# Will this change to a Trainium2 kernel pass its check?

The kernel runs 3 model parts in a row (siglip, confl, internlm) on the 8 cores of one Trainium2 chip. It is written with Tile and Bass and kept as a source tree under src/, which a build step joins into one file. The check builds it, runs it in the instruction-level simulator with the race detector on, and compares the outputs with a reference. The source before the change passes.

## The change

~~~diff
--- /dev/null
+++ b/src/common/gains.py
@@ -0,0 +1,28 @@
+from concourse import mybir
+ALU = mybir.AluOpType
+NORMS = (("siglip_{}_m", 9), ("confl_{}_f1", 8), ("confl_{}_a", 8), ("confl_{}_c", 8), ("confl_{}_f2", 8))
+FIRST = (0, 9, 17, 25, 33)
+M, F1, A, C, F2 = range(5)
+def load(eng, a, s, ins):
+    for (name, k), lo in zip(NORMS, FIRST):
+        for letter, tile in (("g", "gcol"), ("b", "bcol")):
+            eng.dma_start(out=a[tile][:, lo : lo + k], in_=ins[name.format(letter)].rearrange("(p c) -> p c", c=k)).then_inc(s.norm_in, 16)
+def keep(nc, a, s):
+    nc.vector.wait_ge(s.norm_in, 160)
+    nc.vector.tensor_copy(a["gain"][:, :], a["gcol"][:, :])
+def bias(nc, a, s, norm, ps, w, parts, done=True):
+    t, k, lo = nc.tensor, NORMS[norm][1], FIRST[norm]
+    t.wait_ge(s.norm_in, 160)
+    for j, rows in parts:
+        for c in range(k):
+            x = t.matmul(ps[0:rows, j : j + 1], w(c, j), a["bcol"][:, lo + c : lo + c + 1], start=c == 0, stop=c == k - 1, skip_group_check=True)
+    done and x.then_inc(s.nb_pe, 1)
+def add(nc, s, norm, cols, ps):
+    nc.vector.wait_ge(s.nb_pe, norm + 1)
+    nc.vector.tensor_tensor(cols, ps, cols, ALU.add).then_inc(s.nb_dve, 1)
+def scale(nc, a, s, norm, out, w):
+    for c in range(NORMS[norm][1]):
+        g = a["gain"][:, FIRST[norm] + c : FIRST[norm] + c + 1]
+        x = nc.vector.tensor_scalar(out(c), w(c), g, None, ALU.mult)
+    x.then_inc(s.ns_dve, 1)
+
--- a/src/common/own.py
+++ b/src/common/own.py
@@ -8,6 +8,8 @@
 DIRECT = ((0, 3, 4), (0, 2, 3, 4, 5))
 HALVED = (2, 5)
 def place(a, h, k, W):
+    if k < 0:
+        return a.f32(h, W)
     return a.f32(BANK + h, W) if k in DIRECT[h] else a["xown"][:, h, 0:W]
 def ones(a, h, k):
     return (a["selh"], a["selgh"]) if k in DIRECT[h] and k in HALVED else (a["sel"], a["selg"])
@@ -55,12 +57,10 @@
     v.wait_ge(s.own_pe[h], 2 * k + 3)
     v.tensor_scalar(tot[:, 2:3], ps[:, 0:1], ps[:, 0:1], ps[:, 1:2], ALU.mult, ALU.subtract)
     return ps[:, 0:1], rsqrt1(v, tot[:, 2:3], a["nw"][:, h, :])
-def normalize(nc, a, s, h, k, W, gain, bias):
-    v, xn, tmp = nc.vector, a[f"xn{h}"][:, 0:W], a[f"tmp{h}"][:, 0:W]
+def normalize(nc, a, s, h, k, W):
     mean, r = moments(nc, a, s, h, k)
-    v.scalar_tensor_tensor(tmp, place(a, h, k, W), mean, gain, ALU.subtract, ALU.mult)
-    v.drain()
-    v.scalar_tensor_tensor(xn, tmp, r, bias, ALU.mult, ALU.add)
+    nc.vector.drain()
+    nc.vector.tensor_scalar(a[f"xn{h}"][:, 0:W], place(a, h, k, W), mean, r, ALU.subtract, ALU.mult)
     turn(nc, a, s, h, W)
 def turn(nc, a, s, h, W):
     v, xn, K = nc.vector, a[f"xn{h}"][:, 0:W], W // 32
--- a/src/common/plan.py
+++ b/src/common/plan.py
@@ -43,7 +43,7 @@
                 ("iP", F, 128, 2, 129), ("iPz", BF, 128, 2, 2, 2, 64), ("idiag", BF, 128, 2, 128), ("iPT", BF, 128, 2, 64, 2, 2), ("mixI", BF, 128, 2, 128), ("y2o", BF, 128, 256),
                 ("rms1", F, 128, 1), ("rms", F, 128, 1), ("rscale", F, 128, 1))
 def weights():
-    yield chain(86272, 94464, ("normS", BF, 128, 2, 288), ("normL", BF, 128, 10, 256))
+    yield chain(86272, 94464, ("normL", BF, 128, 2, 256), ("gcol", BF, 128, 41), ("bcol", BF, 128, 41), ("gain", F, 128, 41))
     yield chain(94880, 128480, ("sw_qkv", BF, 128, 3, 9, 144), ("sw_o", BF, 128, 2, 1152), ("sw_up", BF, 128, 9, 538), ("sw_down", BF, 128, 5, 1152))
     yield chain(94464, 102656, ("v0", BF, 128, 16, 2, 128))
     yield chain(102656, 110848, ("v1", BF, 128, 16, 2, 128))
@@ -54,6 +54,7 @@
     yield chain(144864, 153056, ("iw_o", BF, 128, 16, 256))
     yield chain(175584, SLAB, ("kTc", BF, 128, 128, 128))
     yield chain(191968, 208352, ("rowT", BF, 1, 2048), ("sg_qkv", BF, 128, 3, 9, 144))
+    yield chain(191968, 201664, ("sg_up", BF, 128, 9, 538))
     yield chain(175584, 191968, ("rowC", BF, 1, 4096))
 def tables():
     for part in (constants, owner, exchange, scratch, weights):
--- a/src/common/sems.py
+++ b/src/common/sems.py
@@ -2,8 +2,8 @@
 at_c at_v at_x con_pool con_dve col_act fin fin1 fin2 fin3 pw_in
 vec_in1 vec_in2 vec_in3 qk_pe qk_dve qk_act v_pe
 v_act v_dve res_pe h1_act h1_dve vec_in cst_dve vec_pe vec_dve rot_pe rot_dve
-rot_act tab_pe tab_dve norm_in row_in glu_pe glu_act glu_dve cv_pe cv_dve cv_tr
-cv_act sent sent0 il_rms il_new il_pt norm_in2 y2_pe y2_act kt_pe kt_act il_pe il_dve il_act il_sq fold_dve il_fold
+rot_act tab_pe tab_dve norm_in glu_pe glu_act glu_dve cv_pe cv_dve cv_tr
+cv_act nb_pe nb_dve ns_dve sent sent0 il_rms il_new il_pt norm_in2 y2_pe y2_act kt_pe kt_act il_pe il_dve il_act il_sq fold_dve il_fold
 fold_pe fold_w fold_k hand_pe y_dve""".split()
 HALVES = ["own_pe", "own_dve", "own_act", "res_in"]
 REMOTE = ["gat0", "gat1", "sct00", "sct01", "sct10", "sct11", "conv", "yout0", "yout1", "yout2", "last", "free", "hello", "rms"]
--- a/src/confl/attn.py
+++ b/src/confl/attn.py
@@ -2,7 +2,7 @@
 from src.common.warm import warm
 from src.confl import chain, plan
 from src.confl.config import D, DH, W
-def run(nc, a, s, stream, n, outs, pieces, k0):
+def run(nc, a, s, stream, n, outs, pieces, k0, behind):
     nc.tensor.wait_ge(s.rot_dve, 7)
     rows = lambda hd: slice(64 * hd, 64 * hd + 64)
     q = lambda hd, t: a["qT"][:, hd, t * 128 : t * 128 + 128]
@@ -15,6 +15,7 @@
     fill = lambda: (warm(nc, a, 5, attention.PV[0][0]), nc.tensor.wait_ge(s.rot_act, 4))
     attention.run(nc, a, s, n, q, k, v, mix, lambda hd: 0.0, DH, 64, fill, {0: [rest], 8: half0[0:2], 9: half0[2:4]})
     mlp.down(out(1), {})
+    behind()
     for h in range(2):
         own.seed(nc, a, s, h, k0, W)
     chain.collect(nc, a, s, 0, k0, 1.0, True)
--- a/src/confl/chain.py
+++ b/src/confl/chain.py
@@ -20,13 +20,12 @@
     v.tensor_copy(x[:, 0:W], new)
     v.drain()
     own.rows(nc, a, s, h, x[:, 0:W])
-def norm(a, n):
-    return a["normL"][:, 2 * n, :], a["normL"][:, 2 * n + 1, :]
-def settle(nc, a, s, h, k, n):
+def settle(nc, a, s, h, k):
     own.average(nc, a, s, h, k)
-    own.normalize(nc, a, s, h, k, W, *norm(a, n))
+    own.normalize(nc, a, s, h, k, W)
 def final(nc, a, s, h, k):
-    v, x, tmp, (gain, bias) = nc.vector, own.place(a, h, k, W), a[f"tmp{h}"][:, 0:W], norm(a, 4)
+    v, x, tmp, gain, bias = nc.vector, own.place(a, h, k, W), a[f"tmp{h}"][:, 0:W], a["normL"][:, 0, :], a["normL"][:, 1, :]
+    v.wait_ge(s.norm_in2, 128)
     mean, r = own.moments(nc, a, s, h, k)
     v.scalar_tensor_tensor(tmp, x, mean, gain, own.ALU.subtract, own.ALU.mult)
     v.drain()
--- a/src/confl/conv.py
+++ b/src/confl/conv.py
@@ -1,5 +1,5 @@
 from concourse import mybir
-from src.common import exchange, mlp, tokens
+from src.common import exchange, gains, mlp, tokens
 from src.common.exchange import ARRIVE
 from src.common.rsqrt import rsqrt
 from src.confl import plan
@@ -9,10 +9,17 @@
 AX = mybir.AxisListType
 GLU = ((0, 1), (2, 3))
 CV = (4, 7, 0, 1)
+def fold(nc, a, s, cols):
+    w = a["cw_pw1"]
+    nc.tensor.wait_ge(s.pw_in, 32)
+    gains.bias(nc, a, s, gains.C, a.f32(7, 2), lambda c, i: w[:, i, c, :], [(i, 128) for i in range(2)])
+    gains.add(nc, s, gains.C, cols, a.f32(7, 2))
+    gains.scale(nc, a, s, gains.C, lambda c: w[:, :, c, :], lambda c: w[:, :, c, :])
 def glu(nc, a, s, stream, h, arrived, vec):
     t, hall, w = nc.tensor, a[f"hall{h}"], a["cw_pw1"]
     t.wait_ge(s.gat[h], ARRIVE * arrived)
-    t.wait_ge(s.pw_in, 32)
+    t.wait_ge(s.ns_dve, gains.C + 1)
+    nc.scalar.wait_ge(s.nb_dve, gains.C + 1)
     for i in (1, 0):
         for c in range(K):
             x = t.matmul(a.f32(GLU[h][i], 256), w[:, i, c, :], tokens.half(hall, c), start=c == 0, stop=c == K - 1)
--- a/src/confl/ff.py
+++ b/src/confl/ff.py
@@ -1,9 +1,21 @@
 from concourse import mybir
-from src.common import mlp
+from src.common import gains, mlp
 from src.confl.config import D, FF, K
 ACT = mybir.ActivationFunctionType
+def fold(nc, a, s, stream, f, norm, bank, load, cols):
+    w = a[f"cw_{f}up"]
+    tiles = w[:, :, :].rearrange("p c (q m) -> p c m q", m=len(FF))
+    nc.tensor.wait_ge(*stream.at(load))
+    gains.bias(nc, a, s, norm, a.f32(bank, 4), lambda c, m: tiles[:, c, m, :], list(enumerate(FF)))
+    def rest():
+        gains.add(nc, s, norm, cols, a.f32(bank, 4))
+        gains.scale(nc, a, s, norm, lambda c: w[:, c, :], lambda c: w[:, c, :])
+    return rest
 def up(nc, a, s, stream, h, f, n, arrived, bias, load, hooks):
     cols = a[f"cw_{f}up"][:, :, :].rearrange("p c (q m) -> p c m q", m=len(FF))
+    norm = {"f1": gains.F1, "f2": gains.F2}[f]
+    nc.tensor.wait_ge(s.ns_dve, norm + 1)
+    nc.scalar.wait_ge(s.nb_dve, norm + 1)
     mlp.up(nc, a, s, h, n, K, lambda c, m: cols[:, c, m, :], FF, ACT.Silu, lambda m: bias[:, m : m + 1], arrived, stream.at(load), hooks)
 def down(nc, a, s, stream, h, f, n, pieces, load, hooks, later=None):
     lhs = lambda m, u: a[f"hid{h}"][:, m, u * 128 : u * 128 + 128]
--- a/src/confl/plan.py
+++ b/src/confl/plan.py
@@ -1,9 +1,9 @@
 from concourse import bass
+from src.common.vectors import spread
 from src.confl.config import TAPS
 (F1UP, F1DOWN, WQ, WK, WV, WO, COS, SIN, B_F1, B_O, PW2, B_PW2, B_F2, F2UP, F2DOWN) = range(20, 35)
 PIDS = 2
 ROW = {"b_f1down": (B_F1, 4), "b_o": (B_O, 5), "b_pw2": (B_PW2, 6), "b_f2down": (B_F2, 7)}
-NORM = ("f1", "a", "c", "f2", "out")
 def vectors(vec, row, ins):
     g = lambda n: ins[f"confl_{n}"]
     for n in ("b_f1up", "b_f2up"):
@@ -37,15 +37,9 @@
     for i in range(2):
         src = rows(ins["confl_w_pw1"], 8)[:, :, bass.ds(pid * 128 + 1024 * i, 128)]
         nc.sync.dma_start(out=a["cw_pw1"][:, i, :, :], in_=src).then_inc(s.pw_in, 16)
-def norm_rows(nc, s, ins, rows):
-    for i, n in enumerate(NORM):
-        for j in range(2):
-            nc.gpsimd.dma_start(out=rows[2 * i + j, :], in_=ins["confl_" + ("g_", "b_")[j] + n]).then_inc(s.row_in, 16)
-def norms(nc, a, s, rows):
-    nc.sync.wait_ge(s.row_in, 160)
-    for g in range(4):
-        src = rows[:, 256 * g : 256 * g + 256].unsqueeze(0).broadcast_to([32, 10, 256])
-        nc.sync.dma_start(out=a["normL"][32 * g : 32 * g + 32, :, :], in_=src).then_inc(s.norm_in2, 16)
+def load_norm(nc, a, s, ins):
+    for i, n in enumerate(("g_out", "b_out")):
+        spread(nc.sync, a["normL"][:, i, :], ins[f"confl_{n}"], s.norm_in2)
 def load_last(eng, a, stream, ins, which):
     name, k = ("f2up", 8) if which == F2UP else ("f2down", 4)
     stream.load(eng, which, a[f"cw_{name}"][:, :, :], rows(ins[f"confl_w_{name}"], k))
--- a/src/confl/qkv.py
+++ b/src/confl/qkv.py
@@ -1,5 +1,5 @@
 from concourse import mybir
-from src.common import mlp, tokens
+from src.common import gains, mlp, tokens
 from src.common.exchange import ARRIVE
 from src.confl import plan
 from src.confl.config import K, SCALE
@@ -8,6 +8,14 @@
 ACC, SWAP, VT = (0, 1, 4), (7, 2), (3, 5)
 ORDER = ((0, 1), (1, 0))
 SWAPPED = (3, 5)
+def fold(nc, a, s, stream, cols):
+    w = a["cw_qkv"]
+    mlp.free(nc, s, 2)
+    for i in range(3):
+        nc.tensor.wait_ge(*stream.at(plan.WQ + i))
+    gains.bias(nc, a, s, gains.A, a.f32(2, 3), lambda c, i: w[:, i, c, :], [(i, 128) for i in range(3)])
+    gains.add(nc, s, gains.A, cols, a.f32(2, 3))
+    gains.scale(nc, a, s, gains.A, lambda c: w[:, :, c, :], lambda c: w[:, :, c, :])
 def project(nc, a, s, stream, h, arrived, vec):
     t, v, hall, w = nc.tensor, nc.vector, a[f"hall{h}"], a["cw_qkv"]
     cols = slice(h * 256, h * 256 + 256)
@@ -29,6 +37,8 @@
         mlp.free(nc, s, SWAP[i])
         t.wait_ge(s.rot_dve, 4 * h + (ORDER[h].index(i) + 1))
         t.matmul(a.f32(SWAP[i], 256), a["swap"][:, :], (a["qraw"], a["kraw"])[i][:, cols], start=True, stop=True).then_inc(s.rot_pe, 1)
+    t.wait_ge(s.ns_dve, gains.A + 1)
+    nc.scalar.wait_ge(s.nb_dve, gains.A + 1)
     t.wait_ge(s.gat[h], ARRIVE * arrived)
     first, second = ORDER[h]
     part(first, 1)
--- a/src/confl/tables.py
+++ b/src/confl/tables.py
@@ -32,5 +32,4 @@
 def loaded(nc, s, stream):
     for i, _ in plan.ROW.values():
         nc.tensor.wait_ge(*stream.at(i))
-    nc.vector.wait_ge(s.norm_in2, 64)
 
--- a/src/prologue.py
+++ b/src/prologue.py
@@ -1,10 +1,10 @@
-from src.common import consts, exchange, vectors
+from src.common import consts, exchange, gains, vectors
 from src.common.exchange import ARRIVE
 from src.confl import plan as cplan
 from src.internlm import plan as iplan
 from src.siglip import entry, qkv
 from src.siglip import plan as splan
-def first(nc, a, s, stream, ins, vs, vc, vt, rows):
+def first(nc, a, s, stream, ins, vs, vc, vt):
     pid = nc.scalar.partition_id()
     entry.load(nc, a, s, ins, pid)
     splan.vectors(vs, ins)
@@ -12,7 +12,6 @@
     splan.load(nc, a, stream, ins)
     consts.make(nc, a, s)
     exchange.prepare(nc, s)
-    cplan.norm_rows(nc, s, ins, rows)
     cplan.vectors(vc, vt, ins)
     iplan.vectors(vc, vt, ins)
     cplan.vectors_pid(vc, ins, pid)
@@ -32,10 +31,10 @@
 def small(nc, a, s, stream, ins):
     for eng in (nc.scalar, nc.gpsimd):
         eng.wait_ge(s.gat[1], ARRIVE)
-    splan.load_norm(nc, a, s, ins)
+    gains.load(nc.gpsimd, a, s, ins)
     splan.load_rows(nc, a, stream, ins)
     cplan.load_rows(nc, a, stream, ins)
-def bulk(nc, a, s, stream, ins, rows, pid):
+def bulk(nc, a, s, stream, ins, pid):
     wait = lambda sem, n: nc.sync.wait_ge(sem, ARRIVE * n)
     keys = lambda *r: iplan.keys(nc.sync, a, stream, ins, range(*r))
     values = lambda *r: iplan.values(nc.sync, a, stream, ins, range(*r))
@@ -48,32 +47,33 @@
     wait(s.sct[1][1], 1)
     keys(0, 1)
     wait(s.gat[1], 2)
-    cplan.norms(nc, a, s, rows)
+    keys(1, 2)
     wait(s.sct[0][1], 2)
-    keys(1, 3)
-    values(2, 3)
+    keys(2, 3)
+    cplan.load(nc, a, stream, ins, cplan.WQ)
     wait(s.sct[1][1], 2)
-    cplan.load(nc, a, stream, ins, cplan.WQ)
     keys(3, 5)
     wait(s.sct[0][1], 3)
-    keys(5, 6)
+    keys(5, 7)
     wait(s.gat[1], 4)
     cplan.load_gated(nc, a, s, ins, pid)
     iplan.weights(nc.sync, a, stream, ins)
     values(0, 2)
+    cplan.load_norm(nc, a, s, ins)
     wait(s.sct[1][1], 4)
-    keys(6, 7)
+    keys(7, 8)
     wait(s.gat[1], 5)
     cplan.load_last(nc.sync, a, stream, ins, cplan.F2UP)
+    values(2, 3)
+    wait(s.conv, 1)
+    cplan.load_last(nc.sync, a, stream, ins, cplan.F2DOWN)
+    wait(s.sct[1][1], 5)
+    iplan.last(nc.sync, a, stream, ins)
+    wait(s.gat[0], 6)
     values(3, 4)
-    wait(s.conv, 1)
-    keys(7, 8)
-    wait(s.sct[1][1], 5)
-    cplan.load_last(nc.sync, a, stream, ins, cplan.F2DOWN)
     wait(s.sct[1][1], 6)
     values(4, 5)
     wait(s.gat[1], 7)
-    iplan.last(nc.sync, a, stream, ins)
     values(5, 8)
 def columns(nc, a, s, vs, vt, vc):
     ps = a.f32(7, vs.w)
--- a/src/schedule.py
+++ b/src/schedule.py
@@ -1,6 +1,6 @@
 from concourse import mybir
 from src import prologue
-from src.common import exchange, mlp, outputs, own, plan, vectors
+from src.common import exchange, gains, mlp, outputs, own, plan, vectors
 from src.common.arena import Arena
 from src.common.exchange import ARRIVE
 from src.common.sems import Sems
@@ -23,48 +23,51 @@
     key = lambda c: keys.chunk(nc, a, s, stream, c, (4, 7))
     got = lambda h, k, factor, seeded=False: chain.collect(nc, a, s, h, k, factor, seeded)
     take = lambda h: chain.handover(nc, a, s, h, 1, 288)
-    go = lambda h, k, n: chain.settle(nc, a, s, h, k, n)
+    go = lambda h, k: chain.settle(nc, a, s, h, k)
     out = lambda h, k: own.launch(nc, a, s, h, k, 256)
     keep = lambda h, k: own.save(nc, a, s, h, k, 256)
     sattn.run(nc, a, s, stream)
     table(nc, a, ACT.Gelu_apprx_tanh, 0)
-    warm(nc, a, 5, 4)
     schain.settle(nc, a, s, 0)
+    gains.add(nc, s, gains.M, S("b_up")[:, 0:5], a.f32(7, 5))
     own.launch(nc, a, s, 0, 0, 288)
     own.save(nc, a, s, 0, 0, 288)
     schain.collect(nc, a, s, 1)
-    warm(nc, a, 4, 4)
+    fold1 = ff.fold(nc, a, s, stream, "f1", gains.F1, 4, cplan.F1UP, C("b_f1up")[:, 0:4])
+    warm(nc, a, 3, 2)
     schain.settle(nc, a, s, 1)
     own.launch(nc, a, s, 1, 0, 288)
     own.save(nc, a, s, 1, 0, 288)
-    warm(nc, a, 7, 4)
-    up_bias = a["vecS"][:, vs.col["b_up"] : vs.col["b_up"] + 4], S("b_up_t")
+    fold1()
+    warm(nc, a, 7, 2)
+    up_bias = S("b_up")[:, 0:5]
     sff.up(nc, a, s, stream, 0, up_bias, {})
     tables.loaded(nc, s, stream)
     tables.expand(nc, a, s, stream, a["taps"])
     cqkv.clear(nc, a, s)
     sff.down(nc, a, s, stream, 0, {})
-    sff.up(nc, a, s, stream, 1, up_bias, {3: lambda: take(0), 4: lambda: go(0, 1, 0)})
+    sff.up(nc, a, s, stream, 1, up_bias, {3: lambda: take(0), 4: lambda: go(0, 1)})
     sff.down(nc, a, s, stream, 1, {1: lambda: out(0, 1)})
     table(nc, a, ACT.Silu, 1)
     tables.turn(nc, a, s)
     warm(nc, a, 3, 4)
     up1 = lambda h, hooks: ff.up(nc, a, s, stream, h, "f1", 10 + 4 * h, 3, C("b_f1up"), cplan.F1UP, hooks)
     down1 = lambda h, hooks: ff.down(nc, a, s, stream, h, "f1", 10 + 4 * h, (24 + 4 * h, 20 + 4 * h, 4), cplan.F1DOWN, hooks)
-    up1(0, {2: lambda: take(1), 3: lambda: go(1, 1, 0)})
+    up1(0, {2: lambda: take(1), 3: lambda: go(1, 1)})
     down1(0, {0: lambda: out(1, 1)})
     nc.tensor.wait_ge(s.tab_dve, 3)
     key(0)
+    cqkv.fold(nc, a, s, stream, C("b_q")[:, 0:3])
     nc.tensor.wait_ge(s.up_act, 14)
-    warm(nc, a, 9, 0)
-    up1(1, {2: lambda: got(0, 2, 0.5), 3: lambda: go(0, 2, 1)})
+    warm(nc, a, 5, 0)
+    up1(1, {2: lambda: got(0, 2, 0.5), 3: lambda: go(0, 2)})
     down1(1, {})
     nc.gpsimd.wait_ge(s.sct[1][1], ARRIVE * 3)
     out(0, 2)
     own.seed(nc, a, s, 1, 2, 256)
     key(1)
     got(1, 2, 0.5, True)
-    go(1, 2, 1)
+    go(1, 2)
     nc.tensor.wait_ge(s.kt_act, 4)
     warm(nc, a, 10, 0)
     cqkv.project(nc, a, s, stream, 0, 4, C1)
@@ -76,14 +79,14 @@
     cqkv.rotate(nc, a, s, 1)
     keep(1, 2)
     outputs.send(nc, s, s.yout0, *((full[0], a[f"y0_{h}"][:, :], h) for h in range(2)))
-    attn.run(nc, a, s, stream, 8, 4, (32, 28, 4), 3)
+    attn.run(nc, a, s, stream, 8, 4, (32, 28, 4), 3, lambda: conv.fold(nc, a, s, C("b_u")[:, 0:2]))
     table(nc, a, ACT.Sigmoid, 3)
-    go(0, 3, 2)
+    go(0, 3)
     out(0, 3)
     key(2)
     keep(0, 3)
     got(1, 3, 1.0, True)
-    go(1, 3, 2)
+    go(1, 3)
     out(1, 3)
     keep(1, 3)
     for b in range(4):
@@ -104,10 +107,11 @@
     conv.norm(nc, a, s, C1)
     for j, h in enumerate((1, 0)):
         conv.project(nc, a, s, stream, h, (40 + 4 * j, 32 + 2 * j, 8 + 2 * j), {})
+    ff.fold(nc, a, s, stream, "f2", gains.F2, 2, cplan.F2UP, C("b_f2up")[:, 0:4])()
     nc.tensor.wait_ge(s.cv_dve, 4)
     for h in (1, 0):
         got(h, 4, 1.0, True)
-        go(h, 4, 3)
+        go(h, 4)
         out(h, 4)
         for c in (5, 6) if h else ():
             key(c)
@@ -158,13 +162,12 @@
     vs, vc, vt = vectors.Vectors(), vectors.Vectors(), vectors.Vectors()
     rows = (outs[0], outs[1][0:256, :], outs[1][256:512, :])
     full = [nc.dram_tensor(f"full{i}", list(o.shape), BF) for i, o in enumerate(rows)]
-    norms = nc.dram_tensor("norms", [10, 1024], BF)
-    done = {(s.fin, 1): [full[0][:, :]], (s.fin1, 1): [full[2][:, :]], (s.fin3, 1): [full[1][:, :]], (s.fin2, 1): a.listed(None, range(8)) + [norms[:, :]]}
+    done = {(s.fin, 1): [full[0][:, :]], (s.fin1, 1): [full[2][:, :]], (s.fin3, 1): [full[1][:, :]], (s.fin2, 1): a.listed(None, range(8))}
     with tc.tile_critical(name="layers", done=done):
-        pid = prologue.first(nc, a, s, stream, ins, vs, vc, vt, norms[:, :])
+        pid = prologue.first(nc, a, s, stream, ins, vs, vc, vt)
         start.run(nc, a, s, stream, a["vecS"][:, vs.col["b_q"] :], lambda: prologue.first_columns(nc, a, s, vs), lambda: prologue.columns(nc, a, s, vs, vt, vc),
                   lambda: prologue.small(nc, a, s, stream, ins))
-        prologue.bulk(nc, a, s, stream, ins, norms[:, :], pid)
+        prologue.bulk(nc, a, s, stream, ins, pid)
         blocks(nc, a, s, stream, vs, vc, full)
         tail(nc, a, s, full)
         mix.values(nc, a, s, stream)
--- a/src/siglip/attn.py
+++ b/src/siglip/attn.py
@@ -1,5 +1,5 @@
-from src.common import attention, mlp
-from src.siglip import chain, plan, qkv
+from src.common import attention, gains, mlp
+from src.siglip import chain, ff, plan, qkv
 from src.siglip.config import D, DH
 def run(nc, a, s, stream):
     q = lambda hd, t: a["qT"][:, hd, t * 128 : t * 128 + 128]
@@ -24,7 +24,11 @@
     attention.run(nc, a, s, 0, q, k, v, mix, lambda hd: a["qkvb"][0:DH, 4 + hd : 5 + hd], DH, 0, fill, {0: [values], 1: [rest], 8: half0[0:3], 9: half0[3:6]})
     mlp.down(project(nc, a, s, stream, 1), {})
     chain.loaded(nc, s, stream)
-    chain.collect(nc, a, s, 0)
+    gains.keep(nc, a, s)
+    nc.vector.wait_ge(*stream.at(plan.UP))
+    gains.scale(nc, a, s, gains.M, lambda c: a["sg_up"][:, c, :], lambda c: a["sw_up"][:, c, :])
+    chain.collect(nc, a, s, 0, lambda: ff.fold(nc, a, s, stream, (0, 1), False))
+    ff.fold(nc, a, s, stream, (2, 3, 4), True)
 def project(nc, a, s, stream, h):
     lhs = lambda m, u: a["mixT"][:, m, h * 256 + u * 128 : h * 256 + u * 128 + 128]
     ready = [(s.at_x, 2 * h + 1), (s.at_x, 2 * h + 2)]
--- a/src/siglip/chain.py
+++ b/src/siglip/chain.py
@@ -4,12 +4,12 @@
 def loaded(nc, s, stream):
     for load in (plan.BO, plan.BD):
         nc.tensor.wait_ge(*stream.at(load))
-    nc.vector.wait_ge(s.norm_in, 128)
-def collect(nc, a, s, h):
+def collect(nc, a, s, h, before=lambda: None):
     own.seed(nc, a, s, h, 0, W)
+    before()
     own.total(nc, a, s, h, 0, W)
     own.update(nc, a, s, h, 0, W)
 def settle(nc, a, s, h):
     own.average(nc, a, s, h, 0)
-    own.normalize(nc, a, s, h, 0, W, a["normS"][:, 0, :], a["normS"][:, 1, :])
+    own.normalize(nc, a, s, h, 0, W)
 
--- a/src/siglip/entry.py
+++ b/src/siglip/entry.py
@@ -1,7 +1,6 @@
-from concourse import bass, mybir
+from concourse import bass
 from src.common import own
 from src.siglip.config import W
-ALU = mybir.AluOpType
 def load(nc, a, s, ins, pid):
     for t in range(4):
         src = ins["siglip_x"][bass.ds(pid * 16 + 128 * t, 16), :]
@@ -16,11 +15,7 @@
     nc.vector.wait_ge(s.res_pe, h + 1)
     own.rows(nc, a, s, h, a.f32(h, W))
 def settle(nc, a, s, h):
-    v = nc.vector
-    mean, r = own.moments(nc, a, s, h, -1)
-    v.drain()
-    v.tensor_scalar(a[f"xn{h}"][:, :], a.f32(h, W), mean, r, ALU.subtract, ALU.mult)
-    own.turn(nc, a, s, h, W)
+    own.normalize(nc, a, s, h, -1, W)
 def residual(nc, a):
     for h in range(2):
         nc.vector.tensor_copy(a["xown"][:, h, 0:W], a.f32(h, W))
--- a/src/siglip/ff.py
+++ b/src/siglip/ff.py
@@ -1,12 +1,19 @@
 from concourse import mybir
-from src.common import mlp
+from src.common import gains, mlp
 from src.siglip import plan
 from src.siglip.config import D, FF, K
 ACT = mybir.ActivationFunctionType
+def columns(w):
+    cols = w[:, :, 0:512].rearrange("p c (q m) -> p c m q", m=4)
+    return lambda c, m: cols[:, c, m, :] if m < 4 else w[:, c, 512:538]
+def fold(nc, a, s, stream, parts, done):
+    nc.tensor.wait_ge(*stream.at(plan.UP))
+    gains.bias(nc, a, s, gains.M, a.f32(7, 5), columns(a["sw_up"]), [(m, FF[m]) for m in parts], done)
 def up(nc, a, s, stream, h, bias, hooks):
-    cols = a["sw_up"][:, :, 0:512].rearrange("p c (q m) -> p c m q", m=4)
-    w = lambda c, m: cols[:, c, m, :] if m < 4 else a["sw_up"][:, c, 512:538]
-    mlp.up(nc, a, s, h, 5 * h, K, w, FF, ACT.Gelu_apprx_tanh, lambda m: bias[0][:, m : m + 1] if m < 4 else bias[1][:, 0:1], 2, stream.at(plan.UP), hooks)
+    w = columns(a["sg_up"])
+    nc.tensor.wait_ge(s.ns_dve, 1)
+    nc.scalar.wait_ge(s.nb_dve, 1)
+    mlp.up(nc, a, s, h, 5 * h, K, w, FF, ACT.Gelu_apprx_tanh, lambda m: bias[:, m : m + 1], 2, stream.at(plan.UP), hooks)
 def down(nc, a, s, stream, h, hooks):
     lhs = lambda m, u: a[f"hid{h}"][0 : FF[m], m, u * 128 : u * 128 + 128]
     ready = [(s.up_act, 5 * h + m + 1) for m in range(5)]
--- a/src/siglip/plan.py
+++ b/src/siglip/plan.py
@@ -1,4 +1,3 @@
-from src.common.vectors import spread
 from src.siglip.config import DH
 WQ, WK, WV, BO, BD, UP, DOWN, DOWN_T, WO = range(9)
 FIRST = 2
@@ -19,9 +18,6 @@
 def load_rows(nc, a, stream, ins):
     for i, n in ((BO, "b_o"), (BD, "b_down")):
         stream.load(nc.scalar, i, a["brow"][:, i - BO, :], ins[f"siglip_{n}"].rearrange("(g w) -> g w", g=4))
-def load_norm(nc, a, s, ins):
-    for i, n in enumerate(("g_m", "b_m")):
-        spread(nc.gpsimd, a["normS"][:, i, :], ins[f"siglip_{n}"], s.norm_in)
 def load_rest(nc, a, s, stream, ins):
     g = lambda n: ins[f"siglip_{n}"]
     put = lambda i, out, in_: stream.load(nc.sync, i, out, in_)
~~~

## Review

The change moves normalization gains into weights, re-plans memory and reorders loads. The memory plan: which tiles lie at the bytes of sg_up, gcol, bcol, gain and normL?

~~~text
$ cat -n src/common/plan.py | sed -n '1,75p'
1	from concourse import mybir
2	BF, F = mybir.dt.bfloat16, mybir.dt.float32
3	SLAB = 208896
4	def chain(o, end, *items):
5	    out = {}
6	    for name, dtype, *shape in items:
7	        n = 4 if dtype == F else 2
8	        for s in shape[1:]:
9	            n *= s
10	        out[name] = (o, shape, dtype)
11	        o += -(-n // 32) * 32
12	    assert o <= end, (items[0][0], o, end)
13	    return out
14	def constants():
15	    yield chain(0, 2176, ("ident", BF, 128, 128), ("sel", BF, 128, 2, 32), ("gsum", F, 128, 128), ("selg", BF, 4, 128),
16	                ("perm", BF, 128, 128), ("fold", F, 128, 32), ("ident32", F, 128, 128), ("junk", F, 128, 8), ("ones", F, 128, 1), ("parity", F, 128, 2))
17	    yield chain(208352, 208896, ("ones1", F, 1, 128), ("eps", F, 1, 2, 2))
18	    yield chain(2176, 11072, ("biasA", BF, 128, 9), ("gainA", F, 128, 9), ("vecS", F, 128, 64),
19	                ("vecC", F, 128, 64), ("taps", F, 128, 17), ("brow", BF, 4, 8, 288), ("qkvb", F, 128, 6))
20	def owner():
21	    both = lambda name, dtype, n: ((name + "0", dtype, 128, n), (name + "1", dtype, 128, n))
22	    yield chain(11072, 22528, ("xown", F, 128, 2, 288), *both("xn", BF, 288), *both("tmp", F, 288),
23	                *both("hsend", BF, 288), ("st", F, 128, 2, 6), ("mv", F, 128, 2, 2), ("tot", F, 128, 2, 4), ("nw", F, 128, 2, 8),
24	                *both("y0_", BF, 288), *both("y1_", BF, 256), ("y2", BF, 128, 256),
25	                ("selh", BF, 128, 2, 32), ("selgh", BF, 4, 128))
26	def exchange():
27	    both = lambda name, *shape: ((name + "0", BF, *shape), (name + "1", BF, *shape))
28	    yield chain(22528, 55296, *both("hall", 128, 8, 288), *both("part", 128, 2, 1152), *both("recv", 128, 2, 1152), *both("hid", 128, 5, 256))
29	    yield chain(50176, 55296, ("y2all", BF, 128, 8, 256))
30	    yield chain(31744, 40960, ("h1", BF, 128, 9, 512))
31	    yield chain(50176, 55296, ("x64", BF, 64, 1152))
32	def scratch():
33	    yield chain(55296, 67776, ("qT", BF, 128, 2, 512), ("kT", BF, 128, 2, 512), ("V", BF, 128, 4, 144), ("P", BF, 128, 3, 512),
34	                ("PT", BF, 128, 2, 512), ("mixT", BF, 128, 2, 512), ("sm", F, 128, 4, 4))
35	    yield chain(55296, 67776, ("rowS", BF, 1, 5632))
36	    yield chain(67776, 86272, ("cs", BF, 128, 2, 4, 32), ("cexp", BF, 128, 8, 128), ("cosT", BF, 128, 512), ("sinT", BF, 128, 512),
37	                ("swap", BF, 128, 128), ("diag", BF, 128, 15, 128), ("uT", BF, 128, 526), ("qraw", BF, 128, 512), ("kraw", BF, 128, 512),
38	                ("vraw", BF, 128, 2, 256), ("rt", F, 128, 2, 256), ("sig", F, 128, 2, 256), ("cst", F, 128, 4, 6), ("cmv", F, 128, 4, 2),
39	                ("csq", F, 128, 2, 4), ("ctot", F, 128, 2, 4), ("cstall", F, 128, 8, 8), ("cn", BF, 128, 4, 128))
40	    yield chain(68288, 70336, ("inverse", BF, 128, 3, 128))
41	    yield chain(67776, 86272, ("it1", F, 128, 256), ("it2", F, 128, 128), ("rot", F, 128, 128), ("prod", F, 128, 256), ("vT", BF, 128, 128),
42	                ("vN", BF, 128, 128), ("qI", BF, 128, 128, 2), ("sT", F, 128, 256), ("im", F, 128, 6), ("isum", F, 128, 10),
43	                ("iP", F, 128, 2, 129), ("iPz", BF, 128, 2, 2, 2, 64), ("idiag", BF, 128, 2, 128), ("iPT", BF, 128, 2, 64, 2, 2), ("mixI", BF, 128, 2, 128), ("y2o", BF, 128, 256),
44	                ("rms1", F, 128, 1), ("rms", F, 128, 1), ("rscale", F, 128, 1))
45	def weights():
46	    yield chain(86272, 94464, ("normS", BF, 128, 2, 288), ("normL", BF, 128, 10, 256))
47	    yield chain(94880, 128480, ("sw_qkv", BF, 128, 3, 9, 144), ("sw_o", BF, 128, 2, 1152), ("sw_up", BF, 128, 9, 538), ("sw_down", BF, 128, 5, 1152))
48	    yield chain(94464, 102656, ("v0", BF, 128, 16, 2, 128))
49	    yield chain(102656, 110848, ("v1", BF, 128, 16, 2, 128))
50	    yield chain(112096, 128480, ("v2", BF, 128, 16, 2, 128), ("v3", BF, 128, 16, 2, 128))
51	    yield chain(128480, 175584, ("cw_f1up", BF, 128, 8, 512), ("cw_f1down", BF, 128, 4, 1024), ("cw_qkv", BF, 128, 3, 8, 128), ("cw_o", BF, 128, 1, 1024),
52	                ("cw_pw1", BF, 128, 2, 8, 128), ("cw_pw2", BF, 128, 1, 1024), ("cw_f2up", BF, 128, 8, 512), ("cw_f2down", BF, 128, 4, 1024))
53	    yield chain(128480, 144864, ("iw_q", BF, 128, 16, 256), ("iw_k", BF, 128, 16, 128), ("iw_v", BF, 128, 16, 128))
54	    yield chain(144864, 153056, ("iw_o", BF, 128, 16, 256))
55	    yield chain(175584, SLAB, ("kTc", BF, 128, 128, 128))
56	    yield chain(191968, 208352, ("rowT", BF, 1, 2048), ("sg_qkv", BF, 128, 3, 9, 144))
57	    yield chain(175584, 191968, ("rowC", BF, 1, 4096))
58	def tables():
59	    for part in (constants, owner, exchange, scratch, weights):
60	        yield from part()
~~~

The change puts sg_up at 191968, where it overlaps rowT, sg_qkv and kTc (lines 55-56); normL now starts at 86272, where normS started (line 46), with gcol, bcol and gain behind it. The hazards are keys overwriting sg_up, bank 2, gain copied then read without a drain, the norm_in2 count and the queue order. In own.py, which PSUM banks do seed, total, update, moments and turn use, and where does the vector engine drain between dependent steps?

~~~text
$ cat -n src/common/own.py | sed -n '1,80p'
1	from concourse import mybir
2	from src.common import exchange
3	from src.common.exchange import ARRIVE
4	from src.common.rsqrt import rsqrt1
5	ALU = mybir.AluOpType
6	BANK = 5
7	BIAS = (0, 1, 4, 5, 6, 7)
8	DIRECT = ((0, 3, 4), (0, 2, 3, 4, 5))
9	HALVED = (2, 5)
10	def place(a, h, k, W):
11	    return a.f32(BANK + h, W) if k in DIRECT[h] else a["xown"][:, h, 0:W]
12	def ones(a, h, k):
13	    return (a["selh"], a["selgh"]) if k in DIRECT[h] and k in HALVED else (a["sel"], a["selg"])
14	def stat(a, h):
15	    return a.bank[BANK + h][:, 500:502]
16	def epsilon(nc, a, h, k, first):
17	    return nc.tensor.matmul(stat(a, h), a["ones1"][:, :], a["eps"][:, int(k > 0), :], start=first, stop=False, skip_group_check=True)
18	def seed(nc, a, s, h, k, W):
19	    t, ps, direct = nc.tensor, a.f32(BANK + h, W), k in DIRECT[h]
20	    t.wait_ge(s.own_dve[h], 2 * k + 2)
21	    t.wait_ge(s.own_act[h], sum(j < k for j in DIRECT[h]))
22	    if direct:
23	        t.matmul(ps, a["ident32"][:, :], a["xown"][:, h, 0:W], start=True, stop=False, skip_group_check=True)
24	    epsilon(nc, a, h, k, not direct)
25	    t.matmul(ps, ones(a, h, k)[1][:, :], a["brow"][:, BIAS[k], 0:W], start=False, stop=False, skip_group_check=True)
26	def total(nc, a, s, h, k, W):
27	    t, ps, recv, sel = nc.tensor, a.f32(BANK + h, W), a[f"recv{h}"], ones(a, h, k)[0]
28	    for u in range(2):
29	        t.wait_ge(s.sct[h][u], ARRIVE * (k + 1))
30	        for g in range(4):
31	            i = t.matmul(ps[32 * g : 32 * g + 32, :], sel[:, u, :], recv[:, u, g * W : g * W + W], start=False, stop=u == 1, skip_group_check=True)
32	    i.then_inc(s.own_pe[h], 1)
33	def add(nc, a, s, h, k, W, factor):
34	    v, x = nc.vector, a["xown"][:, h, 0:W]
35	    v.drain()
36	    v.wait_ge(s.own_pe[h], 2 * k + 2)
37	    if k not in DIRECT[h]:
38	        v.scalar_tensor_tensor(x, a.f32(BANK + h, W), factor, x, ALU.mult, ALU.add)
39	        v.drain()
40	def update(nc, a, s, h, k, W, factor=1.0):
41	    add(nc, a, s, h, k, W, factor)
42	    rows(nc, a, s, h, place(a, h, k, W))
43	def rows(nc, a, s, h, x):
44	    v, st, mv = nc.vector, a["st"][:, h, :], a["mv"][:, h, :]
45	    v.bn_stats(st, x)
46	    v.drain()
47	    v.bn_aggr(mv, st)
48	    v.drain()
49	    v.scalar_tensor_tensor(mv[:, 1:2], mv[:, 0:1], mv[:, 0:1], mv[:, 1:2], ALU.mult, ALU.add).then_inc(s.own_dve[h], 1)
50	def average(nc, a, s, h, k):
51	    nc.tensor.wait_ge(s.own_dve[h], 2 * k + 3)
52	    nc.tensor.matmul(stat(a, h), a["gsum"][:, :], a["mv"][:, h, :], start=False, stop=True, skip_group_check=True).then_inc(s.own_pe[h], 1)
53	def moments(nc, a, s, h, k):
54	    v, ps, tot = nc.vector, stat(a, h), a["tot"][:, h, :]
55	    v.wait_ge(s.own_pe[h], 2 * k + 3)
56	    v.tensor_scalar(tot[:, 2:3], ps[:, 0:1], ps[:, 0:1], ps[:, 1:2], ALU.mult, ALU.subtract)
57	    return ps[:, 0:1], rsqrt1(v, tot[:, 2:3], a["nw"][:, h, :])
58	def normalize(nc, a, s, h, k, W, gain, bias):
59	    v, xn, tmp = nc.vector, a[f"xn{h}"][:, 0:W], a[f"tmp{h}"][:, 0:W]
60	    mean, r = moments(nc, a, s, h, k)
61	    v.scalar_tensor_tensor(tmp, place(a, h, k, W), mean, gain, ALU.subtract, ALU.mult)
62	    v.drain()
63	    v.scalar_tensor_tensor(xn, tmp, r, bias, ALU.mult, ALU.add)
64	    turn(nc, a, s, h, W)
65	def turn(nc, a, s, h, W):
66	    v, xn, K = nc.vector, a[f"xn{h}"][:, 0:W], W // 32
67	    v.drain()
68	    v.transpose(a[f"hsend{h}"][:, 0:W].rearrange("p (c t) -> p c t", c=K), xn.rearrange("p (q c) -> p c q", c=K)).then_inc(s.own_dve[h], 1)
69	def save(nc, a, s, h, k, W):
70	    nc.scalar.wait_ge(s.own_dve[h], 2 * k + 4)
71	    nc.scalar.copy(a["xown"][:, h, 0:W], place(a, h, k, W)).then_inc(s.own_act[h], 1)
72	def launch(nc, a, s, h, k, W, hold=True):
73	    nc.gpsimd.wait_ge(s.own_dve[h], 2 * k + 4)
74	    exchange.gather(nc, s, a[f"hall{h}"][:, :, 0:W], a[f"hsend{h}"][:, 0:W], s.gat[h])
75	    if hold:
76	        exchange.sent(nc, s)
~~~

Those lines show own.py using banks 5 and 6 with drains between dependent vector steps. In docs, what do the pages say of an engine reading its own preceding write without a drain?

~~~text
$ grep -rnE drain docs
(library or docs, not printed)
~~~

The fold of A calls mlp.free for bank 2. In mlp.py, what guards a bank, and does any guard cover a writer from outside the file?

~~~text
$ cat -n src/common/mlp.py | sed -n '1,70p'
1	from concourse import mybir
2	from src.common import exchange, tokens
3	from src.common.exchange import ARRIVE
4	ACT = mybir.ActivationFunctionType
5	def up(nc, a, s, h, n, K, w, sizes, func, bias, arrived, loaded, hooks):
6	    t, hall, hid = nc.tensor, a[f"hall{h}"], a[f"hid{h}"]
7	    t.wait_ge(s.gat[h], ARRIVE * arrived)
8	    t.wait_ge(*loaded)
9	    for m, rows in enumerate(sizes):
10	        ps = a.f32((n + m) % 2, 256)
11	        free(nc, s, (n + m) % 2)
12	        if n + m > 1:
13	            t.wait_ge(s.up_act, n + m - 1)
14	        for c in range(K):
15	            i = t.matmul(ps[0:rows, :], w(c, m), tokens.half(hall, c), start=c == 0, stop=c == K - 1)
16	        i.then_inc(s.up_pe, 1)
17	        nc.scalar.wait_ge(s.up_pe, n + m + 1)
18	        nc.scalar.activation(hid[0:rows, m, :], ps[0:rows, :], func, bias=bias(m)[0:rows, 0:1]).then_inc(s.up_act, 1)
19	        hooks.get(m, lambda: None)()
20	def pieces(D):
21	    return [(u, lo, min(512, D - lo)) for u in range(2) for lo in range(0, D, 512)]
22	def free(nc, s, bank):
23	    if bank in s.pieces:
24	        nc.tensor.wait_ge(*s.pieces.pop(bank))
25	def steps(nc, a, s, h, n, D, lhs, sizes, w, ready, loaded, dve=(), later=None, banks=(2, 3)):
26	    t, part, count = nc.tensor, a[f"part{h}"], len(pieces(D)) // 2
27	    def copied(q):
28	        mine = sum(p in dve for p in range(q))
29	        return n[1] + q - mine, n[2] + mine
30	    def step(q, u, lo, cols):
31	        if q == 0:
32	            t.wait_ge(*loaded)
33	        bank = banks[(n[0] + q) % len(banks)]
34	        free(nc, s, bank)
35	        ps, on_dve = a.f32(bank, cols), q in dve
36	        s.pieces[bank] = (s.dn_dve, copied(q + 1)[1]) if on_dve else (s.dn_act, copied(q + 1)[0])
37	        for m, rows in enumerate(sizes):
38	            if q == 0 or (u == 1 and lo == 0):
39	                t.wait_ge(*ready[m] if q == 0 else ready[-1])
40	            i = t.matmul(ps, lhs(m, u), w[0:rows, m, lo : lo + cols], start=m == 0, stop=m == len(sizes) - 1)
41	        i.then_inc(s.dn_pe, 1)
42	        eng = nc.vector if on_dve else nc.scalar
43	        eng.wait_ge(s.dn_pe, n[0] + q + 1)
44	        out = part[:, u, lo : lo + cols]
45	        (eng.tensor_copy(out, ps) if on_dve else eng.copy(out, ps)).then_inc(s.dn_dve if on_dve else s.dn_act, 1)
46	        if q % count == count - 1:
47	            send = lambda: scatter(nc, a, s, h, u, D, copied(q + 1))
48	            send() if later is None else later.append(send)
49	    return [lambda q=q, p=p: step(q, *p) for q, p in enumerate(pieces(D))]
50	def down(todo, hooks):
51	    for q, step in enumerate(todo):
52	        step()
53	        hooks.get(q, lambda: None)()
54	def scatter(nc, a, s, h, u, D, copies):
55	    nc.gpsimd.wait_ge(s.dn_act, copies[0])
56	    nc.gpsimd.wait_ge(s.dn_dve, copies[1])
57	    exchange.scatter(nc, s, a[f"recv{h}"][:, u : u + 1, 0:D], a[f"part{h}"][:, u : u + 1, 0:D], s.sct[h][u])
~~~

The mlp lines show bank guards kept in s.pieces, which warm and fold bypass unless free is asked. The docs search pointed to docs/trainium-docs/engines/02-vector-engine.md line 349. When, by that page, is a back-to-back vector read of a fresh write exposed?

~~~text
$ cat -n docs/trainium-docs/engines/02-vector-engine.md | sed -n '318,390p'
(library or docs, not printed)
~~~

The docs page just read reports a measurement on trn2 in the default relaxed ordering mode: a one-column tensor_reduce result is read stale when the vector instruction right behind takes it as its per-partition scalar and no semaphore separates the two. The diff alone did not show the whole loading order. In the prologue, do the waits before the loads of F1UP, WQ and pw1 on the sync queue depend on steps that come after the new tensor-engine waits?

~~~text
$ cat -n src/prologue.py | sed -n '1,80p'
1	from src.common import consts, exchange, vectors
2	from src.common.exchange import ARRIVE
3	from src.confl import plan as cplan
4	from src.internlm import plan as iplan
5	from src.siglip import entry, qkv
6	from src.siglip import plan as splan
7	def first(nc, a, s, stream, ins, vs, vc, vt, rows):
8	    pid = nc.scalar.partition_id()
9	    entry.load(nc, a, s, ins, pid)
10	    splan.vectors(vs, ins)
11	    vectors.load(nc.sync, vs, a["rowS"], s.vec_in, slice(splan.FIRST))
12	    splan.load(nc, a, stream, ins)
13	    consts.make(nc, a, s)
14	    exchange.prepare(nc, s)
15	    cplan.norm_rows(nc, s, ins, rows)
16	    cplan.vectors(vc, vt, ins)
17	    iplan.vectors(vc, vt, ins)
18	    cplan.vectors_pid(vc, ins, pid)
19	    vectors.load(nc.sync, vs, a["rowS"], s.vec_in1, slice(splan.FIRST, None))
20	    vectors.load(nc.sync, vt, a["rowT"], s.vec_in3)
21	    vectors.load(nc.sync, vc, a["rowC"], s.vec_in2, slice(-cplan.PIDS))
22	    vectors.load(nc.scalar, vc, a["rowC"], s.vec_in2, slice(-cplan.PIDS, None))
23	    here = nc.sync.partition_id()
24	    nc.tensor.wait_ge(s.con_dve, 1)
25	    return here
26	def first_columns(nc, a, s, vs):
27	    ps = a.f32(7, vs.w)
28	    vectors.columns(nc, a, vs, a["rowS"], ps, (s.vec_in, 16 * splan.FIRST), s.vec_pe, slice(0, 18))
29	    nc.scalar.wait_ge(s.vec_pe, 1)
30	    nc.scalar.copy(a["biasA"][:, :], ps[:, 0:9])
31	    nc.scalar.copy(a["gainA"][:, :], ps[:, 9:18]).then_inc(s.col_act, 1)
32	def small(nc, a, s, stream, ins):
33	    for eng in (nc.scalar, nc.gpsimd):
34	        eng.wait_ge(s.gat[1], ARRIVE)
35	    splan.load_norm(nc, a, s, ins)
36	    splan.load_rows(nc, a, stream, ins)
37	    cplan.load_rows(nc, a, stream, ins)
38	def bulk(nc, a, s, stream, ins, rows, pid):
39	    wait = lambda sem, n: nc.sync.wait_ge(sem, ARRIVE * n)
40	    keys = lambda *r: iplan.keys(nc.sync, a, stream, ins, range(*r))
41	    values = lambda *r: iplan.values(nc.sync, a, stream, ins, range(*r))
42	    wait(s.gat[1], 1)
43	    splan.load_rest(nc, a, s, stream, ins)
44	    cplan.load_first(nc, a, stream, ins)
45	    cplan.load(nc, a, stream, ins, cplan.WO)
46	    cplan.load(nc, a, stream, ins, cplan.PW2)
47	    nc.sync.wait_ge(s.vec_pe, 4)
48	    wait(s.sct[1][1], 1)
49	    keys(0, 1)
50	    wait(s.gat[1], 2)
51	    cplan.norms(nc, a, s, rows)
52	    wait(s.sct[0][1], 2)
53	    keys(1, 3)
54	    values(2, 3)
55	    wait(s.sct[1][1], 2)
56	    cplan.load(nc, a, stream, ins, cplan.WQ)
57	    keys(3, 5)
58	    wait(s.sct[0][1], 3)
59	    keys(5, 6)
60	    wait(s.gat[1], 4)
61	    cplan.load_gated(nc, a, s, ins, pid)
62	    iplan.weights(nc.sync, a, stream, ins)
63	    values(0, 2)
64	    wait(s.sct[1][1], 4)
65	    keys(6, 7)
66	    wait(s.gat[1], 5)
67	    cplan.load_last(nc.sync, a, stream, ins, cplan.F2UP)
68	    values(3, 4)
69	    wait(s.conv, 1)
70	    keys(7, 8)
71	    wait(s.sct[1][1], 5)
72	    cplan.load_last(nc.sync, a, stream, ins, cplan.F2DOWN)
73	    wait(s.sct[1][1], 6)
74	    values(4, 5)
75	    wait(s.gat[1], 7)
76	    iplan.last(nc.sync, a, stream, ins)
77	    values(5, 8)
78	def columns(nc, a, s, vs, vt, vc):
79	    ps = a.f32(7, vs.w)
80	    nc.tensor.wait_ge(s.col_act, 1)
~~~

In prologue.py the load of F1UP stands behind gat[1] at 1, ahead of the new steps; in the new order WQ stands behind gat[1] at 2 and sct[0][1] at 2, which follow the F1 fold's tensor wait on F1UP but come before the fold of A. The change puts the f2 fold in bank 2 right behind conv.project without mlp.free. In conv.py, which banks does project write?

~~~text
$ cat -n src/confl/conv.py | sed -n '1,80p'
1	from concourse import mybir
2	from src.common import exchange, mlp, tokens
3	from src.common.exchange import ARRIVE
4	from src.common.rsqrt import rsqrt
5	from src.confl import plan
6	from src.confl.config import D, EPS, K, TAPS
7	ALU = mybir.AluOpType
8	ACT = mybir.ActivationFunctionType
9	AX = mybir.AxisListType
10	GLU = ((0, 1), (2, 3))
11	CV = (4, 7, 0, 1)
12	def glu(nc, a, s, stream, h, arrived, vec):
13	    t, hall, w = nc.tensor, a[f"hall{h}"], a["cw_pw1"]
14	    t.wait_ge(s.gat[h], ARRIVE * arrived)
15	    t.wait_ge(s.pw_in, 32)
16	    for i in (1, 0):
17	        for c in range(K):
18	            x = t.matmul(a.f32(GLU[h][i], 256), w[:, i, c, :], tokens.half(hall, c), start=c == 0, stop=c == K - 1)
19	        x.then_inc(s.glu_pe, 1)
20	    nc.scalar.wait_ge(s.glu_pe, 2 * h + 1)
21	    nc.scalar.activation(a["sig"][:, h, :], a.f32(GLU[h][1], 256), ACT.Sigmoid, bias=vec("b_gate")).then_inc(s.glu_act, 1)
22	    nc.vector.wait_ge(s.glu_act, h + 1)
23	    nc.vector.wait_ge(s.glu_pe, 2 * h + 2)
24	    nc.vector.scalar_tensor_tensor(a["uT"][:, 7 + 256 * h : 263 + 256 * h], a.f32(GLU[h][0], 256), vec("b_u"), a["sig"][:, h, :], ALU.add, ALU.mult).then_inc(s.glu_dve, 1)
25	def taps(nc, a, s):
26	    p, v = nc.tensor, nc.vector
27	    for t in range(4):
28	        p.wait_ge(s.glu_dve, 2 if t else 1)
29	        for j in range(TAPS):
30	            x = p.matmul(a.f32(CV[t], 128), a["uT"][:, t * 128 + j : t * 128 + j + 128], a["diag"][:, j, :], start=j == 0, stop=j == TAPS - 1)
31	        x.then_inc(s.cv_pe, 1)
32	        v.wait_ge(s.cv_pe, t + 1)
33	        v.bn_stats(a["cst"][:, t, :], a.f32(CV[t], 128))
34	        v.drain()
35	        v.bn_aggr(a["cmv"][:, t, :], a["cst"][:, t, :])
36	    mv, sq = a["cmv"], a["csq"][:, 0, :]
37	    v.drain()
38	    v.tensor_tensor(sq, mv[:, :, 0], mv[:, :, 0], ALU.mult)
39	    v.drain()
40	    v.tensor_tensor(mv[:, :, 1], mv[:, :, 1], sq, ALU.add).then_inc(s.cst_dve, 1)
41	    nc.gpsimd.wait_ge(s.cst_dve, 1)
42	    exchange.gather(nc, s, a["cstall"][:, :, :], mv[:, :, :].rearrange("p t z -> p (t z)"), s.conv)
43	def norm(nc, a, s, vec):
44	    v, tot, sq = nc.vector, a["ctot"], a["csq"][:, 0, :]
45	    v.wait_ge(s.conv, ARRIVE)
46	    v.tensor_reduce(tot[:, :, :], a["cstall"][:, :, :].rearrange("p r (t z) -> p z t r", z=2), AX.X, ALU.add)
47	    v.drain()
48	    v.tensor_scalar(tot[:, :, :], tot[:, :, :], 0.125, None, ALU.mult)
49	    v.drain()
50	    v.tensor_tensor(sq, tot[:, 0, :], tot[:, 0, :], ALU.mult)
51	    v.drain()
52	    v.scalar_tensor_tensor(tot[:, 1, :], sq, EPS, tot[:, 1, :], ALU.subtract, ALU.subtract)
53	    rs = rsqrt(v, tot[:, 1, :], a["csq"])
54	    v.drain()
55	    for n, t in enumerate((2, 3, 0, 1)):
56	        h = t // 2
57	        v.tensor_scalar(a["cn"][:, t, :], a.f32(CV[t], 128), tot[:, 0, t : t + 1], rs[:, t : t + 1], ALU.subtract, ALU.mult).then_inc(s.cv_dve, 1)
58	        nc.tensor.wait_ge(s.cv_dve, n + 1)
59	        nc.tensor.transpose(a.b16(2 + h, 256)[:, (t % 2) * 128 : (t % 2) * 128 + 128], a["cn"][:, t, :], a["ident"][:, :]).then_inc(s.cv_tr, 1)
60	        if t % 2:
61	            nc.scalar.wait_ge(s.cv_tr, n + 1)
62	            nc.scalar.activation(a["mixT"][:, 0, h * 256 : h * 256 + 256], a.b16(2 + h, 256), ACT.Silu, bias=vec("b_dw"), scale=vec("g_dw")).then_inc(s.cv_act, 1)
63	def project(nc, a, s, stream, h, pieces, hooks):
64	    lhs = lambda m, u: a["mixT"][:, 0, h * 256 + u * 128 : h * 256 + u * 128 + 128]
65	    mlp.down(mlp.steps(nc, a, s, h, pieces, D, lhs, [128], a["cw_pw2"], [(s.cv_act, 2 - h)], stream.at(plan.PW2), (1, 3), banks=CV), hooks)
~~~

Conv.project uses banks 4, 7, 0 and 1, and its wait on cv_act 2 follows the ACT reads of banks 2 and 3, which closes the f2 fold's bank. In internlm/plan.py, where do keys land?

~~~text
$ cat -n src/internlm/plan.py | sed -n '1,60p'
1	KEY = range(40, 48)
2	VAL = range(50, 58)
3	W = range(60, 66)
4	WO = 66
5	KB, KQ, VB = 16, 8, 32
6	def vectors(vec, row, ins):
7	    for t in range(2):
8	        vec.add(f"ilm_g{t}", ins["internlm_g_a"][1024 * t : 1024 * t + 1024], 8)
9	    for n in ("cos", "sin"):
10	        row.add(n, ins[f"internlm_{n}"][0, :], starts=(0, 64))
11	def keys(eng, a, stream, ins, chunks):
12	    src = ins["internlm_k_past"].rearrange("(c b) k (q r) e -> c (b k q) (r e)", b=KB, q=KQ)
13	    for c in chunks:
14	        stream.load(eng, KEY[c], a["kTc"][:, KB * c : KB * c + KB, :].rearrange("p b e -> p (b e)"), src[c, :, :])
15	def values(eng, a, stream, ins, chunks):
16	    for c in chunks:
17	        src = ins["internlm_v_past"][KB * c : KB * c + KB].rearrange("(n z) k (p x) e -> z p (n k) (x e)", z=2, x=2)
18	        part, lo = divmod(KB * c, VB)
19	        for z in range(2):
20	            out = a[f"v{part}"][64 * z : 64 * z + 64, lo // 2 : lo // 2 + KB // 2, :, :].rearrange("p n x e -> p n (x e)")
21	            stream.load(eng, VAL[c] + 100 * (1 - z), out, src[z])
22	def weights(eng, a, stream, ins):
23	    for i, n in enumerate("qkv"):
24	        for t in range(2):
25	            src = ins[f"internlm_w_{n}"][1024 * t : 1024 * t + 1024, :].rearrange("(p c) n -> p c n", c=8)
26	            stream.load(eng, W[2 * i + t], a[f"iw_{n}"][:, 8 * t : 8 * t + 8, :], src)
27	def last(eng, a, stream, ins):
28	    stream.load(eng, WO, a["iw_o"][:, :, :], ins["internlm_w_o"].rearrange("(k p) n -> p k n", p=128))
~~~

Keys parts 4 to 6 start at 191968 and cover sg_up; part 4 waits for sct[1][1] twice, parts 5 and 6 for sct[0][1] thrice. In rsqrt.py, does the passing source drain between each dependent pair of vector steps, or does it rely on program order somewhere?

~~~text
$ cat -n src/common/rsqrt.py | sed -n '1,40p'
1	from concourse import mybir
2	from concourse.dve_ops import TENSOR_TENSOR_REDUCE
3	ALU = mybir.AluOpType
4	I32 = mybir.dt.int32
5	MAGIC, STEPS = 1593770737, (1.6214944486454441, 1.889883464723885)
6	def guess(v, y, nx):
7	    v.drain()
8	    v.tensor_scalar(y.bitcast(I32), nx.bitcast(I32), -0.5, float(MAGIC - (1 << 30)), ALU.mult, ALU.add)
9	def rsqrt1(v, nx, w):
10	    y, p, t, u, r = (w[:, i : i + 1] for i in range(5))
11	    guess(v, y, nx)
12	    v.drain()
13	    v.custom_op(TENSOR_TENSOR_REDUCE, out=p, in0=y, in1=y, s0=STEPS[0], s1=nx, accum_out=t)
14	    v.drain()
15	    v.custom_op(TENSOR_TENSOR_REDUCE, out=r, in0=t, in1=t, s0=STEPS[1], s1=p, accum_out=u)
16	    v.drain()
17	    v.tensor_scalar(r, y, t, u, ALU.mult, ALU.mult)
18	    return r
19	def rsqrt(v, nx, w):
20	    y, a = w[:, 0, :], w[:, 1, :]
21	    guess(v, y, nx)
22	    for step in STEPS:
23	        v.drain()
24	        v.tensor_tensor(a, y, y, ALU.mult)
25	        v.drain()
26	        v.tensor_tensor(a, a, nx, ALU.mult)
27	        v.drain()
28	        v.scalar_tensor_tensor(y, a, step, y, ALU.add, ALU.mult)
29	    return y
~~~

Each dependent pair in rsqrt.py and own.py that was read has a drain between; keep and scale in gains.py have a wait on the UP load alone. Still open is the norm_in2 count of 128, which needs the size of spread. In vectors.py, how many increments does one spread give, and does columns fill all rows of the bias columns?

~~~text
$ cat -n src/common/vectors.py | sed -n '1,50p'
1	class Vectors:
2	    def __init__(self):
3	        self.n, self.w, self.col, self.loads, self.cuts = 0, 0, {}, [], []
4	    def add(self, name, ap, k=1, blocks=1, starts=(0,)):
5	        n = ap.shape[0]
6	        self.col[name] = self.w
7	        self.loads.append((self.n, n, ap))
8	        for b in range(blocks):
9	            m = n // blocks
10	            for c in range(k):
11	                self.cuts += [(self.w, self.n + b * m + c, m // k, k, p) for p in starts]
12	                self.w += 1
13	        self.n += n
14	def load(eng, vec, row, sem, part=slice(None)):
15	    for lo, n, ap in vec.loads[part]:
16	        eng.dma_start(out=row[:, lo : lo + n], in_=ap.rearrange("(r n) -> r n", r=1)).then_inc(sem, 16)
17	def columns(nc, a, vec, row, ps, loaded, sem, part=slice(None)):
18	    t, one = nc.tensor, a["ident"][0:1, 0:1]
19	    if not part.start:
20	        t.matmul(ps, a["ident"][:, :], a["sel"][:, 0, 16:17].broadcast_to([128, vec.w]), start=True, stop=True, skip_group_check=True)
21	    t.wait_ge(*loaded)
22	    for w, lo, n, k, p in vec.cuts[part]:
23	        x = t.matmul(ps[p : p + n, w : w + 1], row[:, lo : lo + (n - 1) * k + 1 : k], one, start=True, stop=True, skip_group_check=True)
24	    x.then_inc(sem, 1)
25	def keep(nc, ps, out, ready, sem):
26	    nc.vector.wait_ge(*ready)
27	    nc.vector.tensor_copy(out, ps).then_inc(sem, 1)
28	def spread(eng, out, ap, sem):
29	    W = out.shape[1]
30	    for g in range(4):
31	        row = ap[g * W : g * W + W].rearrange("(r w) -> r w", r=1)
32	        eng.dma_start(out=out[32 * g : 32 * g + 32, :], in_=row.broadcast_to([32, W])).then_inc(sem, 16)
~~~

vectors.py shows four increments of 16 per spread, so two give 128 for norm_in2, and columns, for a part that starts at 0, first writes all rows of its vec.w columns. The detector's exact rule for one vector engine and the semaphore total are still open. Does gain, copied and then read with no drain, stop the run?

## Verdict

1. The change moves gains into weights and biases into bank columns, and moves loads.
2. sg_up at 191968 overlaps kTc parts 4 to 6; prologue.bulk loads them after sct[1][1] twice and sct[0][1] thrice, which follow siglip down. That the core's own share is in that count is likely, not read.
3. Bank 2 for A has mlp.free; for F2 it follows cv_act 2, since conv.project uses banks 4, 7, 0, 1.
4. norm_in is 10 times 16; norm_in2 is two spreads of four times 16. The new tensor waits on F1UP, WQ, pw1 and F2UP meet loads whose sync waits come from earlier steps.
5. gains.keep writes gain on the vector engine, and gains.scale reads gain[:, 0:1] as pointer scalar in the next vector step. Between them stands a wait on stream.at(UP), a DMA load that says nothing of the copy.
6. The old normalize read normS behind its DMA semaphore; rsqrt.py and own.py drain between dependent steps. 02-vector-engine.md reports a similar read as stale, measured on trn2 in the default relaxed ordering mode: a one-column tensor_reduce result taken as per-partition scalar by the vector instruction right behind, with neither a semaphore nor another vector instruction separating the two.
7. This weighs most: the detector likely reports the unordered write and read of gain. The semaphore total stays open and weighs little.

Forecast: data race.

## The check

~~~text
tile_stack_siglip_confl_internlm.py: 42 modules, 1660 lines
E   concourse.bass_interp.WorkerRaceCondition: Worker process crashed during simulation: 1 (exit code 1), 2 (exit code 1), 3 (exit code 1), 4 (exit code 1), 5 (exit code 1), 6 (exit code 1), 7 (exit code 1), 8 (exit code 1)
E   Worker 1 raised bass_rust.RaceCondition: Single-core race (core 0)
E   READ(timed_kernel/gain_191) without proper synchronization with prior op WRITE(timed_kernel/gain_191) which is DVE instruction #82, but this READ is only synchronized with DVE instructions through #79.
E   Prior Instruction I-1103 : DVE TensorCopy wait:S[norm_in]>=160 out=[dt.float32@timed_kernel/gain_191_set:[[41, 128], [1, 41]]] in=[dt.bfloat16@timed_kernel/gcol_189_set:[[41, 128], [1, 41]]]  layer=timed_kernel
E   Current Instruction I-1105 : DVE TensorScalarPtr wait:S[load12]>=16 out=[dt.bfloat16@timed_kernel/sg_up_215_set:[[4842, 128], [1, 538]]] in=[dt.bfloat16@timed_kernel/sw_up_194_set:[[4842, 128], [1, 538]], dt.float32@timed_kernel/gain_191_set:[[41, 128], [1, 1]]] op0=AluOpType.mult reverse0=False op1=AluOpType.bypass reverse1=False apply_transpose=False is_tensor_scalar_addr=False is_scalar_tensor_tensor=False is_tensor_tensor_scan=False negate_second_output=False  layer=timed_kernel
E   Prior WRITE AP: PhysicalAccessPattern(ap=[[41, 128], [1, 41]], offset=0, dtype=dt.float32, dynamic_ap_info=None, memref='timed_kernel/gain_191', memsetref='timed_kernel/gain_191_set', shape_register=None, bass_ap=None)
E   Current READ AP: PhysicalAccessPattern(ap=[[41, 128], [1, 1]], offset=0, dtype=dt.float32, dynamic_ap_info=None, memref='timed_kernel/gain_191', memsetref='timed_kernel/gain_191_set', shape_register=None, bass_ap=None)
E   Shadow view of prior WRITE:703
E   Shadow view of current READ:731
E   Prior Instruction Traceback:
E     File "test_sim_stack_siglip_confl_internlm.py", line 1161, in test_tile_stack_siglip_confl_internlm
E       _rtest()
E     File "test_sim_stack_siglip_confl_internlm.py", line 867, in test_tile_stack_siglip_confl_internlm
E       _ret = tile_stack_siglip_confl_internlm_kernel(tc, ins, outs)
E     File "src/main.py:6, in tile_stack_siglip_confl_internlm_kernel
E       schedule__run(tc, ins, outs)
E     File "src/schedule.py:171, in schedule__run
E       schedule__blocks(nc, a, s, stream, vs, vc, full)
E     File "src/schedule.py:29, in schedule__blocks
E       siglip_attn__run(nc, a, s, stream)
E     File "src/siglip/attn.py:27, in siglip_attn__run
E       common_gains__keep(nc, a, s)
E     File "src/common/gains.py:12, in common_gains__keep
E       nc.vector.tensor_copy(a["gain"][:, :], a["gcol"][:, :])
E   Current Instruction Traceback:
E     File "test_sim_stack_siglip_confl_internlm.py", line 1161, in test_tile_stack_siglip_confl_internlm
E       _rtest()
E     File "test_sim_stack_siglip_confl_internlm.py", line 867, in test_tile_stack_siglip_confl_internlm
E       _ret = tile_stack_siglip_confl_internlm_kernel(tc, ins, outs)
E     File "src/main.py:6, in tile_stack_siglip_confl_internlm_kernel
E       schedule__run(tc, ins, outs)
E     File "src/schedule.py:171, in schedule__run
E       schedule__blocks(nc, a, s, stream, vs, vc, full)
E     File "src/schedule.py:29, in schedule__blocks
E       siglip_attn__run(nc, a, s, stream)
E     File "src/siglip/attn.py:29, in siglip_attn__run
E       common_gains__scale(nc, a, s, common_gains__M, lambda c: a["sg_up"][:, c, :], lambda c: a["sw_up"][:, c, :])
E     File "src/common/gains.py:26, in common_gains__scale
E       x = nc.vector.tensor_scalar(out(c), w(c), g, None, common_gains__ALU.mult)
E   caused by RuntimeError: in instruction I-1105: OpDebugInfo(OpDebugInfoData { op_name: None, tensorizer_id: None, filename: Some("tile_stack_siglip_confl_internlm.py"), lineno: Some(147), bass_funcname: Some("common_gains__scale"), kernel_name: Some("test_tile_stack_siglip_confl_internlm:timed_kernel"), 
E   (The other workers' errors are in this exception's `raised`, and on stderr.)
1 failed
~~~

## Finding the cause

The output answers the open question: the run stops at the read of gain in scale, unordered with the copy in keep on the vector engine. Does a vector drain right behind the copy order the pair, and do the remaining changed steps then pass?

The detector names a READ of gain by DVE instruction I-1105 without proper synchronization with the WRITE of gain by DVE TensorCopy I-1103, which is DVE instruction 82, while the read is synchronized with DVE instructions through 79. The write is gains.keep, src/common/gains.py line 12, called from src/siglip/attn.py line 27; the read is the tensor_scalar in gains.scale, line 26, called from line 29. The wait between them, load12 at 16, is met by the load of sw_up and says nothing of the copy. The change set it off by adding gains.keep and the scale of M behind it with no drain and no semaphore of the copy's own.

~~~diff
--- a/src/common/gains.py
+++ b/src/common/gains.py
@@ -10,6 +10,7 @@
 def keep(nc, a, s):
     nc.vector.wait_ge(s.norm_in, 160)
     nc.vector.tensor_copy(a["gain"][:, :], a["gcol"][:, :])
+    nc.vector.drain()
 def bias(nc, a, s, norm, ps, w, parts, done=True):
     t, k, lo = nc.tensor, NORMS[norm][1], FIRST[norm]
     t.wait_ge(s.norm_in, 160)
~~~

The drain makes the vector engine finish the copy of gain before the first scale reads it, so the reported race should go. The later folds read gain long after, behind the same drain. The check then likely passes, since the banks, key loads and counts that were followed showed no further fault; a second fault hidden behind the first is less likely.

~~~text
tile_stack_siglip_confl_internlm.py: 42 modules, 1661 lines
Relative error of output 0 in the simulator: 3.753e-03
Relative error of output 1 in the simulator: 5.231e-03
Relative error of output 2 in the simulator: 6.570e-03
1 passed
~~~

## Why

In src/common/gains.py, keep copies gcol into the tile gain on the vector engine, and scale, called next from src/siglip/attn.py, reads gain as its scalar operand on the same engine. Between them stood only the wait on stream.at(plan.UP), printed as load12, a semaphore that keep does not increment. The run ended with RaceCondition: the write of gain was DVE instruction 82, while the read was synchronized with DVE instructions through 79. With nc.vector.drain() behind the copy as the only edit, the check passed, which isolates the missing order as the cause. In these runs the copy of gain and its vector read failed with only a load's wait between them and held with a drain between, as bn_stats and bn_aggr in own.rows have before and after the change.

Read before the verdict: src/common/plan.py:1-75, src/common/own.py:1-80, src/common/mlp.py:1-70, docs/trainium-docs/engines/02-vector-engine.md:318-390, src/prologue.py:1-80, src/confl/conv.py:1-80, src/internlm/plan.py:1-60, src/common/rsqrt.py:1-40, src/common/vectors.py:1-50.
